# Will this change to a Trainium2 kernel pass its check?

The kernel runs 3 model parts in a row (gptneo, difft, gpt2xl) on the 8 cores of one Trainium2 chip. It is written with Tile and Bass and kept as a source tree under src/, which a build step joins into one file. The check builds it, runs it in the instruction-level simulator with the race detector on, and compares the outputs with a reference. The source before the change passes.

## The change

~~~diff
--- a/src/common/consts.py
+++ b/src/common/consts.py
@@ -12,7 +12,8 @@
     nc.gpsimd.affine_select(out=far[:], in_=far[:], pattern=[[1, 128]], compare_op=ALU.is_ge, fill=NEG, base=-1, channel_multiplier=-1)
     ones = pool.new("c.ones", [128, 128], F32)
     nc.vector.memset(ones[:], 1.0)
+    nc.vector.memset(pool.new("c.eps", [128, 1], F32)[:], ctx.eps)
     ones16 = pool.new("c.ones16", [128, 128], BF16)
     nc.vector.memset(ones16[:], 1.0)
-BUFFERS = {"c.ident": 256, "c.causal": 256, "c.far": 256, "c.ones": 512, "c.ones16": 256}
+BUFFERS = {"c.ident": 256, "c.causal": 256, "c.far": 256, "c.ones": 512, "c.eps": 4, "c.ones16": 256}
 
--- a/src/common/ctx.py
+++ b/src/common/ctx.py
@@ -7,7 +7,7 @@
     def __init__(self, tc, ins, outs):
         self.tc, self.nc, self.ins, self.outs = tc, tc.nc, ins, outs
         self.pid = tc.nc.partition_id()
-        self.turn = 0
+        self.turn, self.act_set, self.eps = 0, None, 1e-5
         self.ex = {}
     def open(self, stack, buffers, order, plans):
         tc, self.plans = self.tc, plans
--- a/src/common/norm.py
+++ b/src/common/norm.py
@@ -16,10 +16,8 @@
     full, rest = divmod(count, 128)
     k1 = full + bool(rest) if k1 is None else k1
     return [(128, slice(k0, min(k1, full)))] + ([(rest, slice(full, full + 1))] if rest and k1 > full else [])
-def rsqrt_of(ctx, sums, count, eps, n):
-    v = ctx.small.tile([128, n], F32, name="var", tag="var", bufs=2)
-    ctx.nc.vector.tensor_scalar(out=v[:], in0=sums, scalar1=1.0 / count, scalar2=eps, op0=ALU.mult, op1=ALU.add)
-    return rsqrt(ctx, v[:])
+def rsqrt_of(ctx, sums, count, eps):
+    return rsqrt(ctx, sums, eps, 1.0 / count)
 def mean_of(ctx, x16, count, n, plus=None):
     mean = ctx.small.tile([128, n], F32, name="mean", tag="mean", bufs=2)
     sums = column_sums(ctx, x16, count, n)
@@ -39,7 +37,7 @@
     for p, ks in parts(count):
         nc.scalar.activation(out=sq[0:p, ks, :], in_=c[0:p, ks, :], func=ACTF.Square)
     yield True
-    r = rsqrt_of(ctx, column_sums(ctx, sq, count, n), count, eps, n)
+    r = rsqrt_of(ctx, column_sums(ctx, sq, count, n), count, eps)
     scaled = ctx.sums.tile([128, k, n], F32, name="scaled", tag="scaled")
     for piece in range(out.pieces):
         k0, k1 = out.span(piece)
--- a/src/common/rsqrt.py
+++ b/src/common/rsqrt.py
@@ -1,17 +1,15 @@
-from concourse import mybir
-from src.common.types import ALU, F32
-MAGIC = 0x5F1FFFF9
-STEPS = ((0.703952253, 0.703952253 * 2.38924456), (0.5, 1.5))
-def rsqrt(ctx, v, name="rsqrt"):
-    nc, (p, n) = ctx.nc, v.shape
+from src.common.types import ACTF, F32
+LN_EXP = "natural_log_exp_and_others"
+def use_ln_exp(ctx):
+    if ctx.act_set != LN_EXP:
+        ctx.nc.scalar.preload_act_table_set(LN_EXP)
+        ctx.act_set = LN_EXP
+def rsqrt(ctx, v, eps, scale=1.0, name="rsqrt"):
+    p, n = v.shape
+    use_ln_exp(ctx)
     y = ctx.small.tile([128, n], F32, name=name, tag=name, bufs=2)[0:p, :]
-    t = ctx.small.tile([128, n], F32, name=name + "_t", tag=name + "_t", bufs=2)[0:p, :]
-    bits = t.bitcast(mybir.dt.int32)
-    nc.vector.tensor_scalar(out=bits, in0=v.bitcast(mybir.dt.int32), scalar1=1, scalar2=None, op0=ALU.logical_shift_right)
-    nc.vector.tensor_scalar(out=y.bitcast(mybir.dt.int32), in0=bits, scalar1=-1, scalar2=MAGIC, op0=ALU.mult, op1=ALU.add)
-    for slope, top in STEPS:
-        nc.vector.tensor_tensor(out=t, in0=y, in1=y, op=ALU.mult)
-        nc.vector.scalar_tensor_tensor(out=t, in0=t, scalar=-slope, in1=v, op0=ALU.mult, op1=ALU.mult)
-        nc.vector.scalar_tensor_tensor(out=y, in0=t, scalar=top, in1=y, op0=ALU.add, op1=ALU.mult)
+    ctx.nc.scalar.activation(out=y, in_=v, func=ACTF.Ln, bias=ctx.arena["c.eps"][0:p, :], scale=scale)
+    assert eps == ctx.eps
+    ctx.nc.scalar.activation(out=y, in_=y, func=ACTF.Exp, scale=-0.5)
     return y
 
--- a/src/common/softmax.py
+++ b/src/common/softmax.py
@@ -1,8 +1,10 @@
+from src.common.rsqrt import use_ln_exp
 from src.common.types import ACTF, ALU, AXIS, BF16
 def exp_rows(ctx, scores, name="exps", width=512):
     nc, (rows, n) = ctx.nc, scores.shape
     top, total = ctx.tiny("row_max"), ctx.tiny("row_sum")
     nc.vector.tensor_reduce(out=top[0:rows, :], in_=scores, axis=AXIS.X, op=ALU.max, negate=True)
+    use_ln_exp(ctx)
     e = ctx.work.tile([128, width], BF16, name=name, tag=name, bufs=4)
     nc.scalar.activation(out=e[0:rows, 0:n], in_=scores, func=ACTF.Exp, bias=top[0:rows, :], scale=1.0, accum_out=total[0:rows, :])
     inv = ctx.tiny("row_inv")
--- a/src/common/stream.py
+++ b/src/common/stream.py
@@ -6,15 +6,15 @@
         self.behind = None
     def gate(self, arrival):
         self.behind = arrival
-    def load(self, tile, pieces):
+    def load(self, tile, pieces, queues=None):
         tc, sem = self.ctx.tc, self.sems[self.next % RING]
         self.next += 1
         with tc.tile_critical(name=f"load_{self.next}", done={(sem, 16 * len(pieces)): [tile[:]]}):
             if self.behind:
                 self.ctx.nc.sync.wait_ge(*self.behind)
                 self.behind = None
-            for out, in_ in pieces:
-                self.ctx.nc.sync.dma_start(out=out, in_=in_).then_inc(sem, 16)
+            for n, (out, in_) in enumerate(pieces):
+                (queues[n % len(queues)] if queues else self.ctx.nc.sync).dma_start(out=out, in_=in_).then_inc(sem, 16)
 class Panels:
     def __init__(self, ctx, name, rows, cols, per, dtype, part=128):
         self.per, self.rows, self.part, self.cols = per, rows, part, cols
--- a/src/common/vectors.py
+++ b/src/common/vectors.py
@@ -5,7 +5,8 @@
         rows = sum(-(-v.shape[0] // 128) for _, v in vectors)
         assert rows <= 128
         stage = self.stage = ctx.arena.new(f"{name}.rows", [128, 128], BF16)
-        nc.gpsimd.memset(stage[:], 0.0)
+        if any(v.shape[0] % 128 for _, v in vectors):
+            nc.gpsimd.memset(stage[:], 0.0)
         row = 0
         for key, v in vectors:
             full, rest = divmod(v.shape[0], 128)
--- a/src/difft/attn.py
+++ b/src/difft/attn.py
@@ -31,7 +31,7 @@
             nc.tensor.matmul(m, lhsT=turned[u][:, j, :], rhs=v[:, j, :], start=j == 0, stop=j == keys - 1)
         sq, total = ctx.work.tile([128, VE], BF16, name="mix_sq", tag="mix_sq", bufs=1), ctx.tiny("mix_ss")
         nc.scalar.activation(out=sq[:], in_=m, func=ACTF.Square, accum_out=total[:])
-        r = rsqrt_of(ctx, total[:], VE, EPS, 1)
+        r = rsqrt_of(ctx, total[:], VE, EPS)
         nc.vector.tensor_scalar_mul(out=r, in0=r, scalar1=OUT_SCALE)
         mixed[u] = ctx.work.tile([128, 2, E], BF16, name="mixn", tag="mixn")
         nc.vector.scalar_tensor_tensor(out=mixed[u][:].rearrange("p h e -> p (h e)"), in0=m, scalar=r, in1=a["d.gh"][:], op0=ALU.mult, op1=ALU.mult)
--- a/src/difft/ffn.py
+++ b/src/difft/ffn.py
@@ -10,6 +10,7 @@
         f, is_up = m
         if not is_up:
             gates[f] = ctx.work.tile([128, 384], F32, name="silu", tag="silu")
+            ctx.act_set = None
             ctx.nc.scalar.activation(out=gates[f][:, 0:n], in_=bank, func=ACTF.Silu)
         else:
             ctx.nc.vector.tensor_tensor(out=hid[:, f, :], in0=bank, in1=gates[f][:, 0:n], op=ALU.mult)
--- a/src/difft/load.py
+++ b/src/difft/load.py
@@ -1,3 +1,4 @@
+from src.common.rsqrt import use_ln_exp
 from src.common.stream import Panels
 from src.common.types import ACTF, ALU, AXIS, BF16, F32
 from src.common.vectors import Columns
@@ -32,6 +33,7 @@
     pairs = lam[:].rearrange("p (m two) e -> p m two e", two=2)
     nc.vector.tensor_tensor(out=prod[:], in0=pairs[:, :, 0, :], in1=pairs[:, :, 1, :], op=ALU.mult)
     nc.vector.tensor_reduce(out=dots[:], in_=prod[:], axis=AXIS.X, op=ALU.add)
+    use_ln_exp(ctx)
     nc.scalar.activation(out=dots[:], in_=dots[:], func=ACTF.Exp)
     cut = arena.new("d.cut", [128, 1], F32)
     nc.vector.tensor_tensor(out=cut[:], in0=dots[:, 0:1], in1=dots[:, 1:2], op=ALU.subtract)
--- a/src/gpt2xl/config.py
+++ b/src/gpt2xl/config.py
@@ -14,8 +14,8 @@
     "x.cols": (91 * 4, "g.qa", "end"),
     "x.cols.rows": (256, "load", "g.qa"),
     "x.mask": (4, "load", "x.a"),
-    "x.raw": (RAW * STAGE * 512, "g.ob", "g.fa"),
-    "x.kT": (2 * B * PITCH * 2, "g.fa", "x.a"),
+    "x.raw": (RAW * STAGE * 512, "load", "g.ob"),
+    "x.kT": (2 * B * PITCH * 2, "g.qb", "x.a"),
     "x.v": (B * 256 * 2, "d.fa", "x.a"),
     "x.qz": (6 * ZPITCH * 2, "d.fa", "x.a"),
     "x.x3": (SLOTS * 2, "d.qb", "x.a"),
--- a/src/gpt2xl/ffn.py
+++ b/src/gpt2xl/ffn.py
@@ -9,6 +9,7 @@
     hid, w, outs = a.new("x.hid", [128, KF, B], BF16), ctx.xw["up"], blocks(HID)
     def done(f, bank):
         n = bank.shape[0]
+        ctx.act_set = None
         ctx.nc.scalar.activation(out=hid[0:n, f, :], in_=bank, func=ACTF.Gelu_apprx_tanh, bias=ctx.x("b_up", f)[0:n, :], scale=1.0)
     width = dict(outs)
     yield from weights_still(ctx, outs, range(KD), lambda k, f: w(k)[:, f * 128 : f * 128 + width[f]], sequences(ctx.ex["x.h1"]), B, done)
--- a/src/gpt2xl/load.py
+++ b/src/gpt2xl/load.py
@@ -47,7 +47,7 @@
                 _past(ctx, raw, "gpt2xl_k_past", b + RAW * STAGE)
             yield True
 def values(ctx):
-    ctx.nc.gpsimd.memset(ctx.arena.new("x.qz", [128, 2, 3, ZPITCH], BF16)[:], 0.0)
+    ctx.nc.vector.memset(ctx.arena.new("x.qz", [128, 2, 3, ZPITCH], BF16)[:], 0.0)
     ctx.xv = []
     for b in range(0, B, STAGE):
         ctx.xv.append(ctx.arena.piece("x.v", b * 512, [128, STAGE, 4, 64], BF16))
--- a/src/gpt2xl/oproj.py
+++ b/src/gpt2xl/oproj.py
@@ -7,7 +7,7 @@
     nc, count = ctx.nc, 0
     sums = ctx.ex[name]
     send = sums.parts[0]
-    nc.gpsimd.memset(send[:], 0.0)
+    nc.vector.memset(send[:], 0.0)
     for part in (range(0, 10), range(10, KD)):
         bank = ctx.mm()
         view = bank[:, 0 : len(part) * B].rearrange("p (d b) -> p d b", b=B)
--- a/src/gptneo/ffn.py
+++ b/src/gptneo/ffn.py
@@ -6,6 +6,7 @@
     n = tokens(c)
     hid = ctx.arena.new(f"g.hid.{c}", [128, KF, n], BF16)
     def done(f, bank):
+        ctx.act_set = None
         ctx.nc.scalar.activation(out=hid[:, f, :], in_=bank, func=ACTF.Gelu_apprx_tanh, bias=ctx.g("b_up", f), scale=1.0)
     yield from weights_still(ctx, [(f, 128) for f in range(KF)], range(KD), lambda k, f: ctx.gw["up"](k)[:, f * 128 : (f + 1) * 128], ctx.ex[f"g.h1.{c}"], n, done, lead=3, pieces=2)
 def down(ctx, c):
--- a/src/gptneo/load.py
+++ b/src/gptneo/load.py
@@ -7,7 +7,7 @@
 def rows(ctx):
     own = ctx.arena.new("g.own", [80, D], BF16)
     x = ctx.ins["gptneo_x"].rearrange("(g r i) d -> g r i d", g=5, r=8)
-    ctx.stream.load(own, [(own[g * 16 : g * 16 + 16, :], x[g, ctx.mine(1, 1), :, :].rearrange("r i d -> (r i) d")) for g in range(5)])
+    ctx.stream.load(own, [(own[g * 16 : g * 16 + 16, :], x[g, ctx.mine(1, 1), :, :].rearrange("r i d -> (r i) d")) for g in range(5)], (ctx.nc.sync, ctx.nc.scalar))
 def _panels(ctx, name, rows, cols, per, src):
     w = ctx.gw[name] = Panels(ctx, f"g.w{name}", rows, cols, per, BF16)
     w.load(ctx.stream, [(slice(0, cols), ctx.ins[src])])
@@ -16,8 +16,8 @@
     for n in ("k", "q", "v"):
         _panels(ctx, n, D, HEADS * E, 8, f"gptneo_w_{n}")
 def weights2(ctx):
-    ctx.stream.gate(ctx.ex["g.h0.b"].exchange.arrived[1])
     _panels(ctx, "o", HEADS * E, D, 2, "gptneo_w_o")
+def weights3(ctx):
     _panels(ctx, "up", D, HID, 4, "gptneo_w_up")
     _panels(ctx, "dn", HID, D, 2, "gptneo_w_down")
 def columns(ctx):
--- a/src/gptneo/qkv.py
+++ b/src/gptneo/qkv.py
@@ -8,13 +8,13 @@
 def layer_norm(ctx):
     nc, a = ctx.nc, ctx.arena
     x, xn = a["g.own"], a.new("g.xn", [80, D], BF16)
-    stats, mv, var = (t[0:80, :] for t in (ctx.tiny("bn", 24), ctx.tiny("mv", 2), ctx.tiny("ln_var")))
+    stats, mv = (t[0:80, :] for t in (ctx.tiny("bn", 24), ctx.tiny("mv", 2)))
     for j in range(4):
         nc.vector.bn_stats(out=stats[:, 6 * j : 6 * j + 6], in_=x[:, 512 * j : 512 * j + 512])
     nc.vector.bn_aggr(out=mv, in_=stats.rearrange("p (j s) -> p j s", j=4))
-    nc.vector.tensor_scalar_add(out=var, in0=mv[:, 1:2], scalar1=EPS)
-    nc.vector.tensor_scalar(out=xn[:], in0=x[:], scalar1=mv[:, 0:1], scalar2=rsqrt(ctx, var), op0=ALU.subtract, op1=ALU.mult)
+    nc.vector.tensor_scalar(out=xn[:], in0=x[:], scalar1=mv[:, 0:1], scalar2=rsqrt(ctx, mv[:, 1:2], EPS), op0=ALU.subtract, op1=ALU.mult)
     banks = [turn(ctx, [xn[:, (k + j) * 128 : (k + j + 1) * 128] for j in range(8)], 80, 128) for k in range(0, KD, 8)]
+    ctx.g1.turn()
     for c in CHUNKS:
         n, s0 = slots(c), CHUNKS[c][0] * OWN
         for piece, bank in enumerate(banks):
--- a/src/schedule.py
+++ b/src/schedule.py
@@ -9,13 +9,14 @@
     g_load.rows(c)
     consts.make(c)
     g_load.columns(c)
+    g_qkv.layer_norm(c)
+    g_load.weights1(c)
     g_load.more_columns(c)
     d_load.small(c)
-    c.g1.turn()
-    g_qkv.layer_norm(c)
-    g_load.weights1(c)
     x_load.small(c)
+    c.stream.gate(c.ex["g.h0.b"].exchange.arrived[1])
     g_load.weights2(c)
+    x_load.first_keys(c)
 def prepare(c):
     c.g.turn()
     yield True
@@ -27,19 +28,19 @@
 def g_qa(c):
     weave(g_qkv.qkv(c, "a"), (prepare(c), 4, 1))
 def g_qb(c):
-    weave(g_qkv.qkv(c, "b"), (chain(g_attn.attention(c, "a"), g_oproj.project(c, "a")), 1, 1))
+    weave(g_qkv.qkv(c, "b"), (chain(g_attn.attention(c, "a"), g_oproj.project(c, "a")), 1, 0.8), (x_load.keys(c), 2, 1.3))
+    g_load.weights3(c)
 def g_ob(c):
-    x_load.first_keys(c)
-    weave(g_attn.attention(c, "b"), (g_oproj.middle(c, "a"), 3, 1.5))
+    weave(g_attn.attention(c, "b"), (g_oproj.middle(c, "a"), 1, 1.5))
     run(g_oproj.project(c, "b"))
 def g_fa(c):
-    weave(chain(g_ffn.up(c, "a"), g_ffn.down(c, "a")), (x_load.keys(c), 1, 2.4), (g_oproj.middle(c, "b"), 7, 2.5), (g_finish.sums(c, "a"), 25, 4))
+    weave(chain(g_ffn.up(c, "a"), g_ffn.down(c, "a")), (g_oproj.middle(c, "b"), 7, 2.5), (g_finish.sums(c, "a"), 25, 4))
 def g_ub(c):
     d_load.weights1(c)
     weave(g_ffn.up(c, "b"), (g_finish.finish(c, "a"), 5, 1), (d_qkv.qkv(c, "a"), 11, 1.5))
 def g_db(c):
     d_load.weights2(c)
-    weave(g_ffn.down(c, "b"), (chain(d_attn.attention(c, "a"), d_oproj.project(c, "a")), 1, 1.2), (g_finish.sums(c, "b"), 9, 4), (d_oproj.middle(c, "a"), 15, 1))
+    weave(g_ffn.down(c, "b"), (chain(d_attn.attention(c, "a"), d_oproj.project(c, "a")), 1, 1.2), (d_oproj.middle(c, "a"), 14, 1), (g_finish.sums(c, "b"), 9, 4))
 def d_fa(c):
     x_load.values(c)
     weave(chain(d_ffn.up(c, "a"), d_ffn.down(c, "a")), (g_finish.finish(c, "b"), 1, 3))
~~~

## Review

The change moves the rsqrt to the scalar engine, splits a load over two queues, makes a memset conditional and reorders the schedule and the memory of x.raw and x.kT. What does src/schedule.py hold before the change?

~~~text
$ cat -n src/schedule.py | sed -n '1,80p'
1	from src.common import consts, output
2	from src.common.order import chain, part, run, weave
3	from src.common.output import Output, token_tiles
4	from src.common.shared import open_exchange
5	from src.difft import attn as d_attn, config as d_config, ffn as d_ffn, finish as d_finish, load as d_load, oproj as d_oproj, qkv as d_qkv
6	from src.gpt2xl import attn as x_attn, config as x_config, ffn as x_ffn, load as x_load, oproj as x_oproj, qkv as x_qkv
7	from src.gptneo import attn as g_attn, config as g_config, ffn as g_ffn, finish as g_finish, load as g_load, oproj as g_oproj, qkv as g_qkv
8	def start(c):
9	    g_load.rows(c)
10	    consts.make(c)
11	    g_load.columns(c)
12	    g_load.more_columns(c)
13	    d_load.small(c)
14	    c.g1.turn()
15	    g_qkv.layer_norm(c)
16	    g_load.weights1(c)
17	    x_load.small(c)
18	    g_load.weights2(c)
19	def prepare(c):
20	    c.g.turn()
21	    yield True
22	    yield from g_load.residual(c)
23	    yield True
24	    d_load.work(c)
25	    yield True
26	    c.x.turn()
27	def g_qa(c):
28	    weave(g_qkv.qkv(c, "a"), (prepare(c), 4, 1))
29	def g_qb(c):
30	    weave(g_qkv.qkv(c, "b"), (chain(g_attn.attention(c, "a"), g_oproj.project(c, "a")), 1, 1))
31	def g_ob(c):
32	    x_load.first_keys(c)
33	    weave(g_attn.attention(c, "b"), (g_oproj.middle(c, "a"), 3, 1.5))
34	    run(g_oproj.project(c, "b"))
35	def g_fa(c):
36	    weave(chain(g_ffn.up(c, "a"), g_ffn.down(c, "a")), (x_load.keys(c), 1, 2.4), (g_oproj.middle(c, "b"), 7, 2.5), (g_finish.sums(c, "a"), 25, 4))
37	def g_ub(c):
38	    d_load.weights1(c)
39	    weave(g_ffn.up(c, "b"), (g_finish.finish(c, "a"), 5, 1), (d_qkv.qkv(c, "a"), 11, 1.5))
40	def g_db(c):
41	    d_load.weights2(c)
42	    weave(g_ffn.down(c, "b"), (chain(d_attn.attention(c, "a"), d_oproj.project(c, "a")), 1, 1.2), (g_finish.sums(c, "b"), 9, 4), (d_oproj.middle(c, "a"), 15, 1))
43	def d_fa(c):
44	    x_load.values(c)
45	    weave(chain(d_ffn.up(c, "a"), d_ffn.down(c, "a")), (g_finish.finish(c, "b"), 1, 3))
46	def d_qb(c):
47	    x_load.weights1(c)
48	    weave(d_qkv.qkv(c, "b"), (chain(d_finish.finish(c, "a"), x_qkv.first_norm(c)), 5, 1.5))
49	def d_ab(c):
50	    weave(d_attn.attention(c, "b"), (x_qkv.qkv(c), 1, 0.6))
51	    run(d_oproj.project(c, "b"))
52	def x_a(c):
53	    weave(chain(x_attn.attention(c), x_oproj.project(c)), (d_oproj.middle(c, "b"), 4, 3))
54	def d_ub(c):
55	    c.stream.gate(c.ex["d.h1.b"].exchange.arrived[1])
56	    x_load.weights2(c)
57	    x_load.weights3(c)
58	    c.out = [Output(c, 0, f"g.nat.{k}", g_config.slots(k), g_config.D) for k in "ab"] + [Output(c, 1, "d.nat.a", d_config.slots("a"), d_config.D)]
59	    turns = [o.turn(c.arena[y], o.width) for o, y in zip(c.out, ("g.y.a", "g.y.b", "d.y.a"))]
60	    weave(d_ffn.up(c, "b"), (x_oproj.middle(c), 3, 2), (chain(*turns), 2, 0.7))
61	    c.out_sent = output.send(c, "first", c.out)
62	def d_db(c):
63	    run(d_ffn.down(c, "b"))
64	    tiles = [token_tiles(c, 0, g_config.CHUNKS[k], g_config.OWN) for k in "ab"] + [token_tiles(c, 1, d_config.CHUNKS["a"], d_config.OWN)]
65	    output.store(c, "first", c.out, c.out_sent, tiles)
66	def x_f(c):
67	    weave(chain(x_ffn.up(c), x_ffn.down(c)), (d_finish.finish(c, "b"), 8, 4))
68	def end(c):
69	    y1, y2 = Output(c, 1, "d.nat.b", d_config.slots("b"), d_config.D), Output(c, 2, "x.rows", x_config.OWN, x_config.D)
70	    run(y1.turn(c.arena["d.y.b"], y1.width))
71	    sent = output.send(c, "second", [y1])
72	    run(x_ffn.finish(c))
73	    run(y2.turn(c.arena["x.y"], y2.width))
74	    last = output.send(c, "third", [y2])
75	    output.store(c, "second", [y1], sent, [token_tiles(c, 1, d_config.CHUNKS["b"], d_config.OWN)])
76	    rows = c.outs[2].rearrange("(r j) d -> r j d", j=x_config.OWN)
77	    output.store(c, "third", [y2], last, [[(slice(0, x_config.OWN), x_config.OWNERS, rows)]])
78	PHASES = [
79	    ("load", ("g.h0.a", "g.h0.b"), lambda c: start(c)),
80	    ("g.qa", (), lambda c: g_qa(c)),
~~~

How does src/common/ctx.py open the arena and the pools?

~~~text
$ cat -n src/common/ctx.py | sed -n '1,80p'
1	import concourse.bass as bass
2	from src.common.arena import Arena
3	from src.common.exchange import Mesh
4	from src.common.stream import Stream
5	from src.common.types import BF16, F32
6	class Ctx:
7	    def __init__(self, tc, ins, outs):
8	        self.tc, self.nc, self.ins, self.outs = tc, tc.nc, ins, outs
9	        self.pid = tc.nc.partition_id()
10	        self.turn = 0
11	        self.ex = {}
12	    def open(self, stack, buffers, order, plans):
13	        tc, self.plans = self.tc, plans
14	        self.small = stack.enter_context(tc.sbuf_pool(name="small", bufs=4))
15	        self.work = stack.enter_context(tc.sbuf_pool(name="work", bufs=2))
16	        self.sums = stack.enter_context(tc.sbuf_pool(name="sums", bufs=1))
17	        self.arena = Arena(stack.enter_context(tc.sbuf_pool(name="arena", bufs=1)), buffers, order)
18	        self.stream, self.mesh = Stream(self), Mesh(self)
19	        self.psum = {
20	            "mm": stack.enter_context(tc.psum_pool(name="ps_mm", bufs=3)),
21	            "tp": stack.enter_context(tc.psum_pool(name="ps_tp", bufs=2)),
22	            "at": stack.enter_context(tc.psum_pool(name="ps_at", bufs=2)),
23	            "st": stack.enter_context(tc.psum_pool(name="ps_st", bufs=1)),
24	        }
25	    def mm(self, kind="mm"):
26	        return self.psum[kind].tile([128, 512], F32, name=f"bank_{kind}", tag=kind)
27	    def tp(self):
28	        return self.psum["tp"].tile([128, 1024], BF16, name="bank_tp", tag="tp")
29	    def tiny(self, name, cols=1):
30	        return self.small.tile([128, cols], F32, name=name, tag=name)
31	    def mine(self, step, count):
32	        return bass.ds(self.pid * step, count)
~~~

src/common/ctx.py lines 14-24 open the pools and the Arena. Hazard named: the stage in src/common/vectors.py keeps its memset only where some vector's length is no multiple of 128. Which rows of that stage are written, and which does the transpose read?

~~~text
$ cat -n src/common/vectors.py | sed -n '1,50p'
1	from src.common.types import BF16, F32
2	class Columns:
3	    def __init__(self, ctx, name, vectors, queue):
4	        nc, self.at, self.ctx, self.name = ctx.nc, {}, ctx, name
5	        rows = sum(-(-v.shape[0] // 128) for _, v in vectors)
6	        assert rows <= 128
7	        stage = self.stage = ctx.arena.new(f"{name}.rows", [128, 128], BF16)
8	        nc.gpsimd.memset(stage[:], 0.0)
9	        row = 0
10	        for key, v in vectors:
11	            full, rest = divmod(v.shape[0], 128)
12	            if full:
13	                queue.dma_start(out=stage[row : row + full, :], in_=v[0 : full * 128].rearrange("(r c) -> r c", c=128))
14	            if rest:
15	                queue.dma_start(out=stage[row + full : row + full + 1, 0:rest], in_=v[full * 128 : full * 128 + rest].rearrange("(r c) -> r c", r=1))
16	            self.at[key] = (row, full + bool(rest))
17	            row += full + bool(rest)
18	        self.rows = rows
19	    def turn(self):
20	        ctx, rows = self.ctx, self.rows
21	        bank = ctx.tp()
22	        ctx.nc.tensor.transpose(bank[:, 0:rows], self.stage[0:rows, :], ctx.arena["c.ident"][0:rows, 0:rows])
23	        self.tile = ctx.arena.new(self.name, [128, rows], F32)
24	        ctx.nc.vector.tensor_copy(out=self.tile[:], in_=bank[:, 0:rows])
25	    def __call__(self, key, k=None):
26	        row, n = self.at[key]
27	        return self.tile[:, row : row + n] if k is None else self.tile[:, row + k : row + k + 1]
~~~

c.g1.turn() moves into layer_norm. What does src/gptneo/qkv.py do in layer_norm and after it, with which exchange and banks?

~~~text
$ cat -n src/gptneo/qkv.py | sed -n '1,60p'
1	from src.common.evac import evac
2	from src.common.matmul import weights_still
3	from src.common.norm import spread
4	from src.common.rsqrt import rsqrt
5	from src.common.transpose import turn
6	from src.common.types import ALU, BF16, F32
7	from src.gptneo.config import CHUNKS, D, E, EPS, HEADS, KD, OWN, SCALE, T, slots, tokens
8	def layer_norm(ctx):
9	    nc, a = ctx.nc, ctx.arena
10	    x, xn = a["g.own"], a.new("g.xn", [80, D], BF16)
11	    stats, mv, var = (t[0:80, :] for t in (ctx.tiny("bn", 24), ctx.tiny("mv", 2), ctx.tiny("ln_var")))
12	    for j in range(4):
13	        nc.vector.bn_stats(out=stats[:, 6 * j : 6 * j + 6], in_=x[:, 512 * j : 512 * j + 512])
14	    nc.vector.bn_aggr(out=mv, in_=stats.rearrange("p (j s) -> p j s", j=4))
15	    nc.vector.tensor_scalar_add(out=var, in0=mv[:, 1:2], scalar1=EPS)
16	    nc.vector.tensor_scalar(out=xn[:], in0=x[:], scalar1=mv[:, 0:1], scalar2=rsqrt(ctx, var), op0=ALU.subtract, op1=ALU.mult)
17	    banks = [turn(ctx, [xn[:, (k + j) * 128 : (k + j + 1) * 128] for j in range(8)], 80, 128) for k in range(0, KD, 8)]
18	    for c in CHUNKS:
19	        n, s0 = slots(c), CHUNKS[c][0] * OWN
20	        for piece, bank in enumerate(banks):
21	            k, part = 8 * piece, ctx.sums.tile([128, 8, n], F32, name="ln_part", tag="centred")
22	            nc.vector.tensor_tensor(out=part[:], in0=bank[:, :, s0 : s0 + n], in1=spread(ctx.g1("g_a")[:, k : k + 8], n), op=ALU.mult)
23	            nc.vector.tensor_tensor(out=ctx.ex[f"g.h0.{c}"].own(piece)[:], in0=part[:], in1=spread(ctx.g1("b_a")[:, k : k + 8], n), op=ALU.add)
24	            ctx.ex[f"g.h0.{c}"].send(piece)
25	def qkv(ctx, c):
26	    a, n, g = ctx.arena, tokens(c), len(CHUNKS[c])
27	    t0 = CHUNKS[c][0] * 128
28	    if c == "a":
29	        a.new("g.kT", [128, HEADS, T], BF16)
30	        a.new("g.v", [128, 5, HEADS * E], BF16)
31	    qT = a.new(f"g.qT.{c}", [128, HEADS, n], BF16)
32	    def done(m, bank):
33	        what, h = m
34	        view = bank.rearrange("p (r g i) -> p r g i", r=8, g=g)
35	        if what == "v":
36	            vT = ctx.work.tile([128, n], BF16, name="vT", tag="vT")
37	            out = vT[:]
38	        else:
39	            out = a["g.kT"][:, h, t0 : t0 + n] if what == "k" else qT[:, h, :]
40	        evac(ctx, out.rearrange("p (g r i) -> p r g i", r=8, g=g), view, scale=SCALE if what == "q" else None)
41	        if what == "v":
42	            rows = turn(ctx, [vT[:, j * 128 : (j + 1) * 128] for j in range(g)], 128, 128)
43	            evac(ctx, a["g.v"][:, CHUNKS[c][0] : CHUNKS[c][0] + g, h * E : (h + 1) * E], rows)
44	    outs = [((what, h), 128) for what, h in (("k", 0), ("q", 0), ("k", 1), ("q", 1), ("v", 0), ("v", 1))]
45	    yield from weights_still(ctx, outs, range(KD), lambda k, m: ctx.gw[m[0]](k)[:, m[1] * E : (m[1] + 1) * E], ctx.ex[f"g.h0.{c}"], n, done, lead=2, pieces=2)
~~~

The change puts g1.turn, which takes a ctx.tp() bank (vectors.py line 21; ctx.py line 21 gives the pool two), between the banks of line 17 of src/gptneo/qkv.py and their readers at line 22. The remaining doubt on the banks is what turn allocates in src/common/transpose.py. What does turn return, and from which pool?

~~~text
$ cat -n src/common/transpose.py | sed -n '1,30p'
1	def turn(ctx, blocks, rows, cols):
2	    assert len(blocks) * rows <= 1024
3	    view = ctx.tp()[0:cols, 0 : len(blocks) * rows].rearrange("p (b r) -> p b r", r=rows)
4	    for b, block in enumerate(blocks):
5	        ctx.nc.tensor.transpose(view[:, b, :], block, ctx.arena["c.ident"][0:rows, 0:rows])
6	    return view
~~~

The number of banks at line 17 of src/gptneo/qkv.py follows from KD. What is KD in src/gptneo/config.py?

~~~text
$ cat -n src/gptneo/config.py | sed -n '1,60p'
1	T, D, HEADS, E, HID = 640, 2048, 2, 128, 1024
2	KD, KF = D // 128, HID // 128
3	EPS, SCALE = 1e-5, 0.0884
4	CHUNKS = {"a": (0, 1), "b": (2, 3, 4)}
5	OWN = 16
6	def tokens(c):
7	    return 128 * len(CHUNKS[c])
8	def slots(c):
9	    return OWN * len(CHUNKS[c])
10	_AT = {"a": dict(sum="g.fa", o1="g.ob", dn1="g.ub", qkv="g.qa", att="g.qb", o="g.qb", mid="g.ob", up="g.fa", dn="g.fa", fin="g.ub", out="d.ub", out1="d.db"),
11	       "b": dict(sum="g.db", o1="g.fa", dn1="d.fa", qkv="g.qb", att="g.ob", o="g.ob", mid="g.fa", up="g.ub", dn="g.db", fin="d.fa", out="d.ub", out1="d.db")}
12	def _per_chunk(name, size, first, last):
13	    return {f"g.{name}.{c}": (size(c), _AT[c].get(first, first), _AT[c].get(last, last)) for c in CHUNKS}
14	BUFFERS = {
15	    "g.wq": (KD * HEADS * E * 2, "load", "g.qb"),
16	    "g.wk": (KD * HEADS * E * 2, "load", "g.qb"),
17	    "g.wv": (KD * HEADS * E * 2, "load", "g.qb"),
18	    "g.wo": (HEADS * D * 2, "load", "g.ob"),
19	    "g.wup": (KD * HID * 2, "load", "g.ub"),
20	    "g.wdn": (KF * D * 2, "load", "g.db"),
21	    "g.cols1": (32 * 4, "load", "load"),
22	    "g.cols1.rows": (256, "load", "load"),
23	    "g.cols.rows": (256, "load", "g.qa"),
24	    "g.cols": (72 * 4, "g.qa", "d.fa"),
25	    "g.kT": (HEADS * T * 2, "g.qa", "g.ob"),
26	    "g.v": (5 * HEADS * E * 2, "g.qa", "g.ob"),
27	    "g.xT": (KD * 80 * 4, "g.qa", "g.fa"),
28	    "g.xmean": (80 * 4, "g.qa", "g.fa"),
29	    "g.own": (D * 2, "load", "g.qa"),
30	    "g.xn": (D * 2, "load", "g.qa"),
31	    **_per_chunk("h0s", lambda c: KD * slots(c) * 2, "load", "g.qb"),
32	    **_per_chunk("h0", lambda c: KD * tokens(c) * 2, "load", "qkv"),
33	    **_per_chunk("qT", lambda c: HEADS * tokens(c) * 2, "qkv", "att"),
34	    **_per_chunk("mixT", lambda c: HEADS * tokens(c) * 2, "att", "o"),
35	    **_per_chunk("so", lambda c: KD * tokens(c) * 2, "o", "o1"),
36	    **_per_chunk("ro", lambda c: KD * tokens(c) * 2, "o", "mid"),
37	    **_per_chunk("yo", lambda c: KD * slots(c) * 2, "mid", "mid"),
38	    **_per_chunk("x1", lambda c: KD * slots(c) * 4, "mid", "fin"),
39	    **_per_chunk("hs", lambda c: KD * slots(c) * 2, "mid", "up"),
40	    **_per_chunk("hag", lambda c: KD * tokens(c) * 2, "mid", "up"),
41	    **_per_chunk("hid", lambda c: KF * tokens(c) * 2, "up", "dn"),
42	    **_per_chunk("sd", lambda c: KD * tokens(c) * 2, "dn", "dn1"),
43	    **_per_chunk("rd", lambda c: KD * tokens(c) * 2, "dn", "fin"),
44	    **_per_chunk("y", lambda c: KD * slots(c) * 2, "sum", "out"),
45	    **_per_chunk("nat", lambda c: D * 2, "out", "out1"),
46	}
47	EXCHANGES = {}
48	for _c in CHUNKS:
49	    EXCHANGES[f"g.h0.{_c}"] = ("tokens", f"g.h0s.{_c}", f"g.h0.{_c}", KD, slots(_c), 2)
50	    EXCHANGES[f"g.o.{_c}"] = ("sums", f"g.so.{_c}", f"g.ro.{_c}", KD, slots(_c), 2)
51	    EXCHANGES[f"g.h1.{_c}"] = ("tokens", f"g.hs.{_c}", f"g.hag.{_c}", KD, slots(_c), 2)
52	    EXCHANGES[f"g.d.{_c}"] = ("sums", f"g.sd.{_c}", f"g.rd.{_c}", KD, slots(_c), 4)
53	_ALL = ("core_a", "core_b", "hbm")
54	SHARDS = {
55	    **{f"gptneo_w_{n}": (None, _ALL) for n in ("q", "k", "v", "up")},
56	    "gptneo_w_o": (_ALL, None),
57	    "gptneo_w_down": (_ALL, None),
58	    "gptneo_b_up": (_ALL,),
59	}
~~~

Line 3 of src/common/transpose.py takes ctx.tp(), D // 128 = 2048 // 128 = 16, so line 17 fills both slots of tp before g1.turn asks for a third one. Which lines of the docs speak of a deadlock or a wait for a slot of a pool?

~~~text
$ grep -rnE 'Deadlock detected|tile (is|gets) released|released (at|when|after)|waits for .*(slot|buffer|bufs)|slot .*(waits|free)|DeadlockException' docs
(library or docs, not printed)
~~~

The list pointed to docs/trainium-docs/programming-models/02-tile.md, among others at lines 206 and 224; by line 206 the compile stops if an instruction's slot can be freed by nothing but a later instruction of its own engine. Under which rules does the scheduler keep the written order and allot the slots?

~~~text
$ cat -n docs/trainium-docs/programming-models/02-tile.md | sed -n '198,232p'
(library or docs, not printed)
~~~

Line 224 of 02-tile.md says that the scheduler orders by a priority heap and allots slots from a free pool, so without a fixed order g1.turn could perhaps be placed ahead of the two banks; line 206 stands among the notes on a region with a written order. Does src/ fix the written order, and for which engines?

~~~text
$ grep -rnE 'manual_schedule|priority|EngineType|TileContext|tile_critical|no_dep|reuse_waits|act_table|scheduler' src
src/schedule.py:97:    with ctx.tc.manual_schedule():
src/common/stream.py:12:        with tc.tile_critical(name=f"load_{self.next}", done={(sem, 16 * len(pieces)): [tile[:]]}):
src/common/exchange.py:53:        with self.ctx.tc.tile_critical(name=name, done={(step, 1): tensors}):
src/common/exchange.py:58:        with self.ctx.tc.tile_critical(name=f"wait_{name}", done={(step, 1): [tensor]}):
src/common/types.py:3:ALU, ACTF, AXIS, ENG = mybir.AluOpType, mybir.ActivationFunctionType, mybir.AxisListType, mybir.EngineType
~~~

The grep shows manual_schedule once in src/, at src/schedule.py line 97, with no engine list there. What does that region enclose: does it cover start and with it the LayerNorm?

~~~text
$ cat -n src/schedule.py | sed -n '78,112p'
78	PHASES = [
79	    ("load", ("g.h0.a", "g.h0.b"), lambda c: start(c)),
80	    ("g.qa", (), lambda c: g_qa(c)),
81	    ("g.qb", ("g.o.a",), lambda c: g_qb(c)),
82	    ("g.ob", ("g.h1.a", "g.o.b"), lambda c: g_ob(c)),
83	    ("g.fa", ("g.h1.b", "g.d.a"), lambda c: g_fa(c)),
84	    ("g.ub", ("d.h0.a",), lambda c: g_ub(c)),
85	    ("g.db", ("g.d.b", "d.o.a", "d.h1.a"), lambda c: g_db(c)),
86	    ("d.fa", ("d.h0.b", "d.d.a"), lambda c: d_fa(c)),
87	    ("d.qb", ("x.h0",), lambda c: d_qb(c)),
88	    ("d.ab", ("d.o.b",), lambda c: d_ab(c)),
89	    ("x.a", ("d.h1.b", "x.o"), lambda c: x_a(c)),
90	    ("d.ub", ("x.h1", "d.d.b"), lambda c: d_ub(c)),
91	    ("d.db", ("x.d",), lambda c: d_db(c)),
92	    ("x.f", (), lambda c: x_f(c)),
93	    ("end", (), lambda c: end(c)),
94	]
95	ORDER = [name for name, _, _ in PHASES]
96	def trace(ctx):
97	    with ctx.tc.manual_schedule():
98	        for _, exchanges, phase in PHASES:
99	            for name in exchanges:
100	                open_exchange(ctx, name)
101	            phase(ctx)
102	            ctx.mesh.next_phase()
103	        ctx.mesh.close()
~~~

The lines of 02-tile.md above 198 were not yet read: they may say which engines a region without a list orders. What do they say of the default and of the slots?

~~~text
$ cat -n docs/trainium-docs/programming-models/02-tile.md | sed -n '160,202p'
(library or docs, not printed)
~~~

Line 97 has no engine list and 02-tile.md line 184 then orders each engine as written, so the third bank cannot overtake. A refusal could come while the source is traced, before any slot is scheduled: the new call preload_act_table_set must exist and accept the name natural_log_exp_and_others. Which lines of lib/concourse define both?

~~~text
$ grep -rnE 'def preload_act_table_set|natural_log_exp_and_others' lib/concourse
(library or docs, not printed)
~~~

The list showed preload_act_table_set in bass_core_rust.pyi line 488 and the set's name in act_sets.py line 205, so these two exist. The hazard of the third tp bank is closed on both sides by the lines that were read. Does the changed kernel stop at that cycle?

## Verdict

1. The change moves g1.turn from before layer_norm (schedule.py line 14) to behind line 17 of src/gptneo/qkv.py. Before, its bank was copied out before the LayerNorm took any.
2. ctx.py line 21 gives tp two slots. Line 17 calls turn, which takes a tp bank (transpose.py line 3), for k = 0 and 8, since KD = 2048 // 128 = 16. Both slots are then held.
3. g1.turn asks for a third tp bank (vectors.py line 21). The vector engine copies it to g1.tile at line 24. The readers of the first two banks come later, at qkv.py line 22, on the vector engine, and take g1("g_a") from g1.tile.
4. The third transpose waits for a slot, the slot for line 22, and line 22 for g1.tile: a cycle. manual_schedule without a list (schedule.py line 97) keeps the written order on each engine, so the transpose cannot overtake. 02-tile.md line 206 stops the compile for a slot that nothing but a later instruction of the same engine frees; here the tensor engine needs the slot and the vector engine frees it, so that line does not name this cycle.
5. Stage memset: g_a and b_a have, likely, 2048 entries, a multiple of 128. No length was read.
6. Trace of the source: preload_act_table_set (bass_core_rust.pyi line 488) and the set's name (act_sets.py line 205) exist.
7. Open: the queue split of the load, the gate, the activation tables, and whether the longer lives of x.raw and x.kT still fit. A refusal for memory is possible but weighs less.

Forecast: deadlock.

## The check

~~~text
tile_stack_gptneo_difft_gpt2xl.py: 39 modules, 1386 lines
E   concourse.bass_interp.DeadlockException: Deadlock detected!
E   Tile bank_tp_207 (needed by I-208, InstMatmult from src/common/vectors.py:23) is waiting for a slot of tag 'tp' of pool 'ps_tp' (bufs=2); all of that tag's slots are held by bank_tp_189, bank_tp_198.
E   If the tiles on a line above must be live at the same time, raise bufs= for their tag or give some of them another tag.
Core 0 deadlocked waiting for tile slot bank_tp_207 (space=PSUM, bytes=262144, tag=Some("tp_ps_tp_117")) in I-208
(cores stuck: [0]; every core's waits and its program are in check.log)
1 failed
~~~

## Finding the cause

Yes: the build stopped at that cycle, with bank_tp_207 waiting at vectors.py line 23 while bank_tp_189 and bank_tp_198 hold both slots of tp. How do lines 8 to 26 of src/gptneo/qkv.py now read, so that the turn can be set elsewhere?

~~~text
$ cat -n src/gptneo/qkv.py | sed -n '8,26p'
8	def layer_norm(ctx):
9	    nc, a = ctx.nc, ctx.arena
10	    x, xn = a["g.own"], a.new("g.xn", [80, D], BF16)
11	    stats, mv = (t[0:80, :] for t in (ctx.tiny("bn", 24), ctx.tiny("mv", 2)))
12	    for j in range(4):
13	        nc.vector.bn_stats(out=stats[:, 6 * j : 6 * j + 6], in_=x[:, 512 * j : 512 * j + 512])
14	    nc.vector.bn_aggr(out=mv, in_=stats.rearrange("p (j s) -> p j s", j=4))
15	    nc.vector.tensor_scalar(out=xn[:], in0=x[:], scalar1=mv[:, 0:1], scalar2=rsqrt(ctx, mv[:, 1:2], EPS), op0=ALU.subtract, op1=ALU.mult)
16	    banks = [turn(ctx, [xn[:, (k + j) * 128 : (k + j + 1) * 128] for j in range(8)], 80, 128) for k in range(0, KD, 8)]
17	    ctx.g1.turn()
18	    for c in CHUNKS:
19	        n, s0 = slots(c), CHUNKS[c][0] * OWN
20	        for piece, bank in enumerate(banks):
21	            k, part = 8 * piece, ctx.sums.tile([128, 8, n], F32, name="ln_part", tag="centred")
22	            nc.vector.tensor_tensor(out=part[:], in0=bank[:, :, s0 : s0 + n], in1=spread(ctx.g1("g_a")[:, k : k + 8], n), op=ALU.mult)
23	            nc.vector.tensor_tensor(out=ctx.ex[f"g.h0.{c}"].own(piece)[:], in0=part[:], in1=spread(ctx.g1("b_a")[:, k : k + 8], n), op=ALU.add)
24	            ctx.ex[f"g.h0.{c}"].send(piece)
25	def qkv(ctx, c):
26	    a, n, g = ctx.arena, tokens(c), len(CHUNKS[c])
~~~

In the log, the question is whether the scheduler names the instructions that hold the two slots, such as reads of bank_tp_189 and bank_tp_198.

~~~text
$ grep -rnE 'bank_tp_189|bank_tp_198|bank_tp_207' check.log
30878:Core 0 deadlocked waiting for tile slot bank_tp_207 (space=PSUM, bytes=262144, tag=Some("tp_ps_tp_117")) in instruction I-208
37478:E   Tile bank_tp_207 (needed by I-208, InstMatmult from src/common/vectors.py:23) is waiting for a slot of tag 'tp' of pool 'ps_tp' (bufs=2); all of that tag's slots are held by bank_tp_189, bank_tp_198.
~~~

Line 30878 of the log names I-208 as waiting for the slot of bank_tp_207 and does not name the readers; line 22 of src/gptneo/qkv.py gives them. Does the build pass once g1.turn stands between lines 15 and 16, where its bank is copied out before the second LayerNorm bank is needed?

The message names bank_tp_207, the bank of Columns.turn at src/common/vectors.py line 23, waiting for a slot of tag tp with bufs=2 that bank_tp_189 and bank_tp_198 hold. Those two are the banks of line 16 of src/gptneo/qkv.py, one for k = 0 and one for k = 8. Their readers at line 22 are also readers of g1("g_a"), that is of the tile copied from bank_tp_207. So the third transpose waits for line 22 to free a slot, and line 22 waits for the third transpose. The manual schedule keeps the written order on each engine. The change set it off by placing ctx.g1.turn() at line 17, behind the two banks; before, it ran ahead of layer_norm.

~~~diff
--- a/src/gptneo/qkv.py
+++ b/src/gptneo/qkv.py
@@ -13,8 +13,8 @@
         nc.vector.bn_stats(out=stats[:, 6 * j : 6 * j + 6], in_=x[:, 512 * j : 512 * j + 512])
     nc.vector.bn_aggr(out=mv, in_=stats.rearrange("p (j s) -> p j s", j=4))
     nc.vector.tensor_scalar(out=xn[:], in0=x[:], scalar1=mv[:, 0:1], scalar2=rsqrt(ctx, mv[:, 1:2], EPS), op0=ALU.subtract, op1=ALU.mult)
+    ctx.g1.turn()
     banks = [turn(ctx, [xn[:, (k + j) * 128 : (k + j + 1) * 128] for j in range(8)], 80, 128) for k in range(0, KD, 8)]
-    ctx.g1.turn()
     for c in CHUNKS:
         n, s0 = slots(c), CHUNKS[c][0] * OWN
         for piece, bank in enumerate(banks):
~~~

The kernel should build and likely pass. The bank of g1.turn is freed by the copy at its end, so the two LayerNorm banks need no more than the two slots. The statistics still come ahead of g1's copy on the vector engine. The memory of x.kT is the likely remaining risk.

~~~text
tile_stack_gptneo_difft_gpt2xl.py: 39 modules, 1386 lines
Relative error of output 0 in the simulator: 4.757e-03
Relative error of output 1 in the simulator: 6.747e-03
Relative error of output 2 in the simulator: 8.115e-03
1 passed
~~~

The fix was run again with one part left out at a time (lines of the changed kernel):
- src/gptneo/qkv.py:16: needed; without it: E   AttributeError: 'common_vectors__Columns' object has no attribute 'tile'
- src/gptneo/qkv.py:17: needed; without it: E   AssertionError: g.cols1

## Why

In the changed src/gptneo/qkv.py, line 16 takes two tp banks, filling both slots of tag tp. Line 17 calls g1.turn, whose transpose needs a third, bank_tp_207. Line 22 reads the first two together with g1("g_a"), which is copied out of the third. So this transpose waits for a slot, and the reads that would free one wait for its result. By 02-tile.md, a manual_schedule region without engines=, as at src/schedule.py line 97, keeps each engine's written order, so the transpose cannot overtake. The build stopped with bank_tp_189 and bank_tp_198 holding both slots; swapping lines 16 and 17, with nothing else altered, passed.

In these runs, taking g1's bank between the two LayerNorm banks and their reads, which need g1's copy, failed; taking it and writing its copy ahead of both banks held.

Read before the verdict: src/schedule.py:1-80, src/common/ctx.py:1-80, src/common/vectors.py:1-50, src/gptneo/qkv.py:1-60, src/common/transpose.py:1-30, src/gptneo/config.py:1-60, docs/trainium-docs/programming-models/02-tile.md:198-232, src/schedule.py:78-112, docs/trainium-docs/programming-models/02-tile.md:160-202.
